# Will this change to a Trainium2 kernel pass its check?

The kernel runs 3 model parts in a row (pythia, phi, minicpm) on the 8 cores of one Trainium2 chip. It is written with Tile and Bass and kept as a source tree under src/, which a build step joins into one file. The check builds it, runs it in the instruction-level simulator with the race detector on, and compares the outputs with a reference. The source before the change passes.

## The change

~~~diff
--- a/src/minicpm/config.py
+++ b/src/minicpm/config.py
@@ -24,12 +24,12 @@
 Q = Chunks((0, 14), (14, 20))
 GATE_UP = Chunks((0, 3), (3, 6), (6, 9), (9, 11), (11, 15), (15, 18), (18, 20))
 GATE_UP_IN = ("filled", "filled", "score", "score", "more", "context", "context")
-DOWN = Chunks((0, 2), (3, 5), (2, 3))
+DOWN = Chunks((0, 2), (2, 4), (4, 5))
 ROW_GC = 0
 ROW_COS = ROW_GC + C
 ROW_SIN = ROW_COS + 32
 ROW_END = ROW_SIN + 32
-WARM = {"queries": 1, "mix": 1, "x2": 3, "shares": 8}
+WARM = {"queries": 1, "mix": 1, "x2": 3, "activation": 4, "hid": 1, "shares": 8}
 ROW_BYTES = 2048
 SHARDS = shards(
     columns=("w_q", "w_kv", "w_o", "w_gate", "w_up"), rows=("w_down",),
--- a/src/minicpm/ffn.py
+++ b/src/minicpm/ffn.py
@@ -5,8 +5,6 @@
 from src.common.reduce import group_sums
 from src.minicpm.config import B, BL, DOWN, EPS, GATE_UP, GW, HW, KT_F, REM
 COLUMNS = ((0, 192), (192, 192), (384, 192), (576, 224))
-REST = "rest"
-PARTS = (REST, range(0, KT_F // 2), range(KT_F // 2, KT_F))
 def _gate_up_bank(k, rows=slice(0, P)):
     return k.whole("gate_up")[rows, 0:448].rearrange("p (j n) -> p j n", j=2)
 def clear_gate_slots(k):
@@ -37,33 +35,20 @@
         for rows, (a, w) in zip(GROUPS, COLUMNS):
             out = _gate_up_bank(k, rows)[:, :, 0:w]
             k.mm(out, k.h2t[:, t, :], GATE_UP.of(k.wg, t, 2)[:, :, a : a + w], start=t == 0)
-def _of_part(columns, part):
-    if part is REST:
-        return columns[..., KT_F * B :]
-    return columns[..., 0 : KT_F * B].rearrange("q ... (p t) -> q ... p t", t=KT_F)[..., part.start : part.stop]
-def gate_up_part(k, tiles, part):
-    for t in tiles:
-        for rows, (a, w) in list(zip(GROUPS, COLUMNS))[-1 if part is REST else 0 :]:
-            weights = GATE_UP.of(k.wg, t, 2)[:, :, a : a + w]
-            k.mm(_of_part(_gate_up_bank(k, rows)[:, :, 0:w], part), k.h2t[:, t, :], _of_part(weights, part))
-def gated_activation(k, part):
-    gu, gz = _gate_up_bank(k), _of_part(k.gz[:], part)
-    gate, up = (_of_part(gu[:, j, :], part) for j in range(2))
-    k.act.activation(gz, gate, ACT.Silu, scale=k.r2[:])
-    return k.dve.scalar_tensor_tensor(_of_part(k.hid[:], part), up, k.r2[:], gz, ALU.mult, ALU.mult)
-def hid_transposes(k, part):
+def gated_activation(k):
+    gu = _gate_up_bank(k)
+    k.act.activation(k.gz[:], gu[:, 0, :], ACT.Silu, scale=k.r2[:])
+    return k.dve.scalar_tensor_tensor(k.hid[:], gu[:, 1, :], k.r2[:], k.gz[:], ALU.mult, ALU.mult)
+def hid_transposes(k):
     banks = [k.whole16("hid", g) for g in range(4)]
     last, rest = GROUPS[3], slice(KT_F * B, KT_F * B + B)
-    if part is REST:
-        k.tr(banks[3][0:REM, rest], k.hid[last, KT_F * B :], k.ident[last, last])
-        k.copy_words("a", k.hidr[:], banks[3][0:REM, rest])
-        return
-    for t in part:
+    k.tr(banks[3][0:REM, rest], k.hid[last, 192:224], k.ident[last, last])
+    for t in range(KT_F):
         for rows, bank in zip(GROUPS, banks):
-            k.tr(bank[rows, B * t : B * t + B], k.hid[rows, t : KT_F * B : KT_F], k.ident[rows, rows])
-    cols = slice(B * part.start, B * part.stop)
+            k.tr(bank[rows, B * t : B * t + B], k.hid[rows, t : 192 : KT_F], k.ident[rows, rows])
     for g, (rows, bank) in enumerate(zip(GROUPS, banks)):
-        k.copy_words("va"[g % 2], k.hidt[rows].rearrange("p t b -> p (t b)")[:, cols], bank[rows, cols])
+        k.copy_words("va"[g % 2], k.hidt[rows].rearrange("p t b -> p (t b)"), bank[rows, 0 : KT_F * B])
+    k.copy_words("a", k.hidr[:], banks[3][0:REM, rest])
 def down_bank(k, half):
     return k.whole("down", half)[:, 0:HW]
 def residual(k):
@@ -75,7 +60,7 @@
         for g in groups:
             at = GW * (g - groups[0]) + HW * half
             k.mm(down_bank(k, half)[GROUPS[g], :], hid, w[:, at : at + HW])
-    for hid, w in ((k.hidr[:], k.wdr[:]), *((k.hidt[:, t, :], DOWN.of(k.wd, t)) for t in range(KT_F - 1))):
+    for hid, w in ((k.hidr[:], k.wdr[:]), *((k.hidt[:, t, :], DOWN.of(k.wd, t)) for t in (0, 1, 4, 2, 3))):
         for half in range(2):
             tile_(hid, w, half)
     for half, letter in enumerate("va"):
@@ -103,11 +88,11 @@
     sum_of_squares(k)
     gate_up(k, (*range(0, 10, 2), *range(1, 10, 2)))
     rms_of_x2(k)
-    for part in PARTS:
-        gate_up_part(k, (*range(10, KD, 2), *range(11, KD, 2)), part)
-        k.activated = gated_activation(k, part)
-    for part in PARTS:
-        hid_transposes(k, part)
+    gate_up(k, (*range(10, KD, 2), *range(11, KD, 2)))
+    k.activated = gated_activation(k)
+    k.wait("activation")
+    hid_transposes(k)
+    k.wait("hid")
     down(k)
     send_shares(k)
     yield
--- a/src/minicpm/plan.py
+++ b/src/minicpm/plan.py
@@ -90,7 +90,7 @@
 }
 BANKS = {
     "whole": (0, 1, 2, 3, 4, 5, 6, 7),
-    "wait": {"queries": 3, "mix": 2, "x2": 0, "shares": 7},
+    "wait": {"queries": 3, "mix": 2, "x2": 0, "activation": 4, "hid": 7, "shares": 7},
     "x": (0, 1),
     "rows": 0,
     "rms": 2,
~~~

## Review

The change merges three gate/up parts into one, reorders the down tiles and adds the waits "activation" on bank 4 and "hid" on bank 7. How does src/minicpm/ffn.py use the banks and the tiles before the change?

~~~text
$ cat -n src/minicpm/ffn.py | sed -n '1,80p'
1	from src.common.base import ACT, ALU, D, KD, P
2	from src.common.exchange import Rows, all_to_all
3	from src.common.norm import inverse_rms, sum_over
4	from src.common.pe import GROUPS
5	from src.common.reduce import group_sums
6	from src.minicpm.config import B, BL, DOWN, EPS, GATE_UP, GW, HW, KT_F, REM
7	COLUMNS = ((0, 192), (192, 192), (384, 192), (576, 224))
8	REST = "rest"
9	PARTS = (REST, range(0, KT_F // 2), range(KT_F // 2, KT_F))
10	def _gate_up_bank(k, rows=slice(0, P)):
11	    return k.whole("gate_up")[rows, 0:448].rearrange("p (j n) -> p j n", j=2)
12	def clear_gate_slots(k):
13	    k.dve.memset(_gate_up_bank(k, slice(0, 96))[:, :, 192:224], 0.0)
14	def _x2t(k, half):
15	    return k.x2t[:, 10 * half : 10 * half + 10]
16	def load_silu_table(k):
17	    k.act.activation(k.gz[:, 0:1], k.mhalf[:, 0:1], ACT.Silu)
18	def square_x2(k):
19	    for half in range(2):
20	        k.act.activation(k.sq2[:, 10 * half : 10 * half + 10], _x2t(k, half), ACT.Square)
21	def apply_g_m(k):
22	    done = []
23	    for odd, lo, hi in ((0, 0, 2), (0, 2, 5), (1, 0, 5), (0, 5, 10), (1, 5, 10)):
24	        tiles = slice(2 * lo + odd, 2 * hi, 2)
25	        gain = k.gmt[:, tiles].unsqueeze(2).to_broadcast([P, hi - lo, B])
26	        done.append(k.mul("v", k.h2t[:, tiles, :], _x2t(k, odd)[:, lo:hi, :], gain))
27	    return done
28	def sum_of_squares(k):
29	    sum_over(k, k.sqs[:], k.sq2[:].rearrange("p t b -> p b t"))
30	def rms_of_x2(k):
31	    acc = k.whole("squares")[:, 0:1]
32	    for rows in GROUPS:
33	        k.mm(acc[rows, :], k.sqs[:], k.ones[:, 0:1], start=True)
34	    inverse_rms(k, k.r2[:], acc, D, EPS)
35	def gate_up(k, tiles):
36	    for t in tiles:
37	        for rows, (a, w) in zip(GROUPS, COLUMNS):
38	            out = _gate_up_bank(k, rows)[:, :, 0:w]
39	            k.mm(out, k.h2t[:, t, :], GATE_UP.of(k.wg, t, 2)[:, :, a : a + w], start=t == 0)
40	def _of_part(columns, part):
41	    if part is REST:
42	        return columns[..., KT_F * B :]
43	    return columns[..., 0 : KT_F * B].rearrange("q ... (p t) -> q ... p t", t=KT_F)[..., part.start : part.stop]
44	def gate_up_part(k, tiles, part):
45	    for t in tiles:
46	        for rows, (a, w) in list(zip(GROUPS, COLUMNS))[-1 if part is REST else 0 :]:
47	            weights = GATE_UP.of(k.wg, t, 2)[:, :, a : a + w]
48	            k.mm(_of_part(_gate_up_bank(k, rows)[:, :, 0:w], part), k.h2t[:, t, :], _of_part(weights, part))
49	def gated_activation(k, part):
50	    gu, gz = _gate_up_bank(k), _of_part(k.gz[:], part)
51	    gate, up = (_of_part(gu[:, j, :], part) for j in range(2))
52	    k.act.activation(gz, gate, ACT.Silu, scale=k.r2[:])
53	    return k.dve.scalar_tensor_tensor(_of_part(k.hid[:], part), up, k.r2[:], gz, ALU.mult, ALU.mult)
54	def hid_transposes(k, part):
55	    banks = [k.whole16("hid", g) for g in range(4)]
56	    last, rest = GROUPS[3], slice(KT_F * B, KT_F * B + B)
57	    if part is REST:
58	        k.tr(banks[3][0:REM, rest], k.hid[last, KT_F * B :], k.ident[last, last])
59	        k.copy_words("a", k.hidr[:], banks[3][0:REM, rest])
60	        return
61	    for t in part:
62	        for rows, bank in zip(GROUPS, banks):
63	            k.tr(bank[rows, B * t : B * t + B], k.hid[rows, t : KT_F * B : KT_F], k.ident[rows, rows])
64	    cols = slice(B * part.start, B * part.stop)
65	    for g, (rows, bank) in enumerate(zip(GROUPS, banks)):
66	        k.copy_words("va"[g % 2], k.hidt[rows].rearrange("p t b -> p (t b)")[:, cols], bank[rows, cols])
67	def down_bank(k, half):
68	    return k.whole("down", half)[:, 0:HW]
69	def residual(k):
70	    for half in range(2):
71	        for g, rows in enumerate(GROUPS):
72	            k.mm(down_bank(k, half)[rows, :], k.own[:, 2 * g + half, :], k.part[:], start=True)
73	def down(k):
74	    def tile_(hid, w, half, groups=range(4)):
75	        for g in groups:
76	            at = GW * (g - groups[0]) + HW * half
77	            k.mm(down_bank(k, half)[GROUPS[g], :], hid, w[:, at : at + HW])
78	    for hid, w in ((k.hidr[:], k.wdr[:]), *((k.hidt[:, t, :], DOWN.of(k.wd, t)) for t in range(KT_F - 1))):
79	        for half in range(2):
80	            tile_(hid, w, half)
~~~

Which order do the main FFN generator, the sharing of results and the waits have before the change?

~~~text
$ cat -n src/minicpm/ffn.py | sed -n '81,140p'
81	    for half, letter in enumerate("va"):
82	        for n, groups in enumerate((range(2), range(2, 4))):
83	            tile_(k.hidt[:, KT_F - 1, :], k.wdl[n][:], half, groups)
84	        k.copy(letter, k.psend[:, HW * half : HW * half + HW], down_bank(k, half))
85	def send_shares(k):
86	    all_to_all(k, k.shares, k.psend[:], "R (g S i) f -> S (R i) (g f)", i=BL, g=len(GROUPS))
87	def sum_shares(k):
88	    for half, letter in enumerate("va"):
89	        acc = k.whole("out", half)[:, 0:HW]
90	        group_sums(k, acc, k.sel4[:], k.shares, HW * half)
91	        k.copy(letter, k.fin[:, HW * half : HW * half + HW], acc)
92	def send_out(k):
93	    rows = Rows.in_groups(k.fin[:], k.rows_of_out, BL)
94	    k.xch.all_to_root(k.xch.flow(), rows.pieces, [k.rows_of_out])
95	def store_out(k):
96	    for half, queue in enumerate((k.sp, k.act)):
97	        rows = slice(B // 2 * half, B // 2 * half + B // 2)
98	        k.xch.store(queue, k.out[rows, :], k.rows_of_out[rows, :])
99	def ffn(k):
100	    square_x2(k)
101	    k.x2_is_here, *_ = apply_g_m(k)
102	    yield
103	    sum_of_squares(k)
104	    gate_up(k, (*range(0, 10, 2), *range(1, 10, 2)))
105	    rms_of_x2(k)
106	    for part in PARTS:
107	        gate_up_part(k, (*range(10, KD, 2), *range(11, KD, 2)), part)
108	        k.activated = gated_activation(k, part)
109	    for part in PARTS:
110	        hid_transposes(k, part)
111	    down(k)
112	    send_shares(k)
113	    yield
114	    k.wait("shares")
115	    sum_shares(k)
116	    send_out(k)
117	    yield
118	    store_out(k)
119	    k.xch.settle()
120	    k.xch.close()
~~~

Which banks does the BANKS table list for gate_up, hid and down, and what else depends on those banks?

~~~text
$ cat -n src/minicpm/plan.py | sed -n '81,150p'
81	    "sqs": held([P, B], "ffn"),
82	    "r2": held([P, 1], "ffn", F32),
83	    "gz": held([P, 224], "mix ffn", F32),
84	    "hid": held([P, 224], "ffn"),
85	    "hidt": held([P, KT_F, B], "ffn"),
86	    "hidr": held([REM, B], "ffn"),
87	    "own": held([P, CORES, B], "mix ffn"),
88	    "psend": held([P, GW], "ffn"),
89	    "fin": held([P, GW], "ffn"),
90	}
91	BANKS = {
92	    "whole": (0, 1, 2, 3, 4, 5, 6, 7),
93	    "wait": {"queries": 3, "mix": 2, "x2": 0, "shares": 7},
94	    "x": (0, 1),
95	    "rows": 0,
96	    "rms": 2,
97	    "w_uk": (1, 2),
98	    "new": 1,
99	    "queries": 2,
100	    "turned": 0,
101	    "absorbed": (0, 1),
102	    "rope": 3,
103	    "keys": (0, 2),
104	    "staging": (((2, 3), (2, 3)), ((2, 3), (0, 1)), ((4, 5), (6, 7)), ((4, 5), (6, 7))),
105	    "position": (6, 7),
106	    "columns": 5,
107	    "received": (3, 0, 1),
108	    "scores": ((0, 1, 2, 3), (4, 5, 6, 7)),
109	    "weights": {(0, 0): (0, 1), (0, 2): (2, 3), (1, 0): (1, 3), (1, 2): (4, 5), (1, 3): (1, 3)},
110	    "context": (0, 2),
111	    "reciprocals": (2, 6),
112	    "heads": (0, 1, 2),
113	    "mix": (0, 1, 3, 4, 7),
114	    "w_o": (2, 6),
115	    "x2": (3, 4),
116	    "gate_up": 1,
117	    "squares": 7,
118	    "hid": (0, 1, 3, 4),
119	    "down": (2, 6),
120	    "out": (0, 1),
121	}
~~~

Where over the whole of src/ are DOWN, WARM, wait, activated, Chunks, w_down and wd read or set?

~~~text
$ grep -rnE 'DOWN|WARM|def wait|\.wait\(|activated|class Chunks|w_down|\.wd\b|wdr' src
src/pythia/config.py:21:    columns=("w_q", "w_k", "w_v", "w_up"), rows=("w_down",), entries=("b_q", "b_k", "b_v", "b_up"), w_o=(PAIRS, None)
src/pythia/config.py:41:WARM = {"x": 6, "statistics": 7, "second gains": 4}
src/pythia/layer.py:18:    TILES, BANKS, SHARDS, WARM = plan.TILES, plan.BANKS, config.SHARDS, config.WARM
src/pythia/loads.py:22:    w_down = k.ins["w_down"].rearrange("(f p) n -> p f n", p=P)
src/pythia/loads.py:27:        halves = [(wdn[:, f : f + NF // 2, :], w_down[:, f : f + NF // 2, a:b]) for f in (0, NF // 2)]
src/common/layer.py:28:        return [self.mm(out, zeros(self, P), moving, start=True) for _ in range(self.WARM[wait])]
src/common/stream.py:35:class Chunks:
src/phi/config.py:32:DOWN_EARLY = 7
src/phi/config.py:35:    columns=("w_q", "w_k", "w_v", "w_up"), rows=("w_down", "w_o"),
src/phi/config.py:40:WARM = {}
src/phi/layer.py:22:    TILES, BANKS, SHARDS, WARM = plan.TILES, plan.BANKS, config.SHARDS, config.WARM
src/phi/plan.py:4:    AHEAD, CUT, DC, DOWN_EARLY, EARLY, E, FL, GW, HL, JT, KC, KS, MIXED, NL, QKV, ROT, ROWS, T, TT, UP, UP_EARLY,
src/phi/plan.py:12:    **{f"wda{j}": held([P, CUT], ("begin" if j < DOWN_EARLY else "up") + " filled") for j in range(JT)},
src/phi/plan.py:13:    **{f"wdb{j}": held([P, D - CUT], ("begin" if j < DOWN_EARLY else "up") + " last") for j in range(JT)},
src/phi/up.py:4:from src.phi.config import DOWN_EARLY, JT, TT, UP
src/phi/up.py:5:from src.phi.loads import residual, w_down, w_v
src/phi/up.py:69:    k.stream.run("phi_down_weights", [*residual(k), *w_v(k), *w_down(k, 0, DOWN_EARLY)])
src/phi/up.py:82:    k.stream.run("phi_more_down_weights", w_down(k, DOWN_EARLY, JT))
src/phi/loads.py:29:def w_down(k, j0, j1):
src/phi/loads.py:30:    down = k.ins["w_down"][:, :].rearrange("(m j) n -> m j n", m=P)
src/phi/out.py:21:    store(0, k.sp, k.heir.activated)
src/minicpm/mix.py:62:    k.wait("mix")
src/minicpm/mix.py:72:    k.wait("x2")
src/minicpm/config.py:27:DOWN = Chunks((0, 2), (3, 5), (2, 3))
src/minicpm/config.py:32:WARM = {"queries": 1, "mix": 1, "x2": 3, "shares": 8}
src/minicpm/config.py:35:    columns=("w_q", "w_kv", "w_o", "w_gate", "w_up"), rows=("w_down",),
src/minicpm/layer.py:24:    TILES, BANKS, SHARDS, WARM = plan.TILES, plan.BANKS, config.SHARDS, config.WARM
src/minicpm/layer.py:44:    def wait(self, name, moving=None):
src/minicpm/plan.py:4:    B, BL, C, DOWN, FL, GATE_UP, GATE_UP_IN, GW, H, HE, HL, HQ, KT_F, KV, NL, Q, QW, REM, ROT, ROW, ROW_END, ST,
src/minicpm/plan.py:16:    **DOWN.tiles("wd", lambda n: [P, n, D], lambda load: "x2 ffn" if load == 1 else "mix ffn"),
src/minicpm/plan.py:18:    "wdr": held([REM, D], "mix ffn"),
src/minicpm/attention.py:83:    k.wait("queries")
src/minicpm/ffn.py:6:from src.minicpm.config import B, BL, DOWN, EPS, GATE_UP, GW, HW, KT_F, REM
src/minicpm/ffn.py:78:    for hid, w in ((k.hidr[:], k.wdr[:]), *((k.hidt[:, t, :], DOWN.of(k.wd, t)) for t in range(KT_F - 1))):
src/minicpm/ffn.py:108:        k.activated = gated_activation(k, part)
src/minicpm/ffn.py:114:    k.wait("shares")
src/minicpm/loads.py:4:    C, DOWN, FL, GATE_UP, GATE_UP_IN, KT_F, Q, QW, ROW_BYTES, ROW_COS, ROW_GC, ROW_SIN,
src/minicpm/loads.py:30:def w_down(k, n):
src/minicpm/loads.py:31:    pieces = lambda t, a, b: [(t[:].rearrange("p t n -> p (t n)"), long_rows(k, "w_down", D, a, b, slice(0, KT_F * P)))]
src/minicpm/loads.py:32:    return DOWN.loads(k.wd, pieces, [n], ROW_BYTES)
(44 lines in all)
~~~

The printed lines show the wd tiles of load 0, 1 and 2, bank 4 shared by hid and x2, and bank 7 by squares and wait. How does minicpm's wait at line 44 build its warm-up?

~~~text
$ cat -n src/minicpm/layer.py | sed -n '1,80p'
1	from src.common.base import BANK, BF16, D, P
2	from src.common.layer import Layer
3	from src.minicpm import config, plan
4	from src.minicpm.attention import context_stage, more, score
5	from src.minicpm.config import B, LATENT, MIXED, QUERIES
6	from src.minicpm.ffn import ffn
7	from src.minicpm.front import absorb, ask, keys, prepare, turn_x
8	from src.minicpm.loads import cache as cache_loads, gate_up, query_weights, rope_keys_of_all, vectors, w_o, w_q
9	from src.minicpm.mix import mix, x2
10	def hand(k):
11	    k.stream.run("minicpm_queries", query_weights(k))
12	def fetch(k):
13	    k.stream.run("minicpm_vectors", [*vectors(k), *w_q(k, 1)])
14	def cache(k):
15	    k.stream.run("minicpm_cache", cache_loads(k, 0, 1))
16	def more_cache(k):
17	    k.stream.run("minicpm_more_cache", [*rope_keys_of_all(k), *cache_loads(k, 2)], k.xch.last_send)
18	def early(k):
19	    k.stream.run("minicpm_early", [w_o(k)])
20	def filled(k):
21	    k.stream.run("minicpm_filled", gate_up(k, "filled"))
22	class MiniCPM(Layer):
23	    NAME = "minicpm"
24	    TILES, BANKS, SHARDS, WARM = plan.TILES, plan.BANKS, config.SHARDS, config.WARM
25	    FLOWS = config.FLOWS
26	    STAGES = {
27	        "hand": hand, "fetch": fetch, "cache": cache, "more_cache": more_cache, "prepare": prepare,
28	        "early": early, "filled": filled, "turn": turn_x, "ask": ask, "absorb": absorb, "keys": keys, "score": score,
29	        "more": more,
30	        "context": context_stage, "mix": mix, "x2": x2, "ffn": ffn,
31	    }
32	    def start(self):
33	        self.banks = [self.bank("whole", [P, BANK], at=n) for n in range(8)]
34	        self.banks16 = [b[:].bitcast(BF16) for b in self.banks]
35	    def receives(self):
36	        self.qrecv, self.kvrecv, self.shares = (self.inbox[0:B, cols] for cols in (QUERIES, LATENT, slice(None)))
37	        self.mrecv = self.inbox[:, MIXED]
38	        self.rows_of_out = self.nc.dram_tensor("minicpm_rows", [B, D], BF16)[:, :]
39	        return [self.inbox[:], self.x2t[:], self.rows_of_out]
40	    def whole(self, purpose, at=None):
41	        return self.banks[self.bank_number(purpose, at)][:]
42	    def whole16(self, purpose, at=None):
43	        return self.banks16[self.bank_number(purpose, at)]
44	    def wait(self, name, moving=None):
45	        return self.idle(self.whole("wait", name), name, moving)
~~~

The grep showed that src/common/layer.py line 28 multiplies zeros with a moving operand, WARM[wait] times. What are its operand shapes?

~~~text
$ cat -n src/common/layer.py | sed -n '1,80p'
1	from src.common.arena import Scope
2	from src.common.base import ACT, ALU, F32, P
3	from src.common.constants import zeros
4	from src.common.exchange import Exchange
5	from src.common.pipeline import Handshake
6	from src.common.stream import Stream
7	class Core:
8	    def __init__(self, tc, arena):
9	        self.tc, self.nc, self.arena = tc, tc.nc, arena
10	        self.stream, self.xch, self.hands = Stream(tc), Exchange(tc, arena), Handshake(tc)
11	        self.shared = Scope(arena, "shared")
12	class Layer(Scope):
13	    def __init__(self, core, ins, out):
14	        super().__init__(core.arena, self.NAME, core.shared)
15	        self.tc, self.nc, self.ins, self.out = core.tc, core.nc, ins, out
16	        self.stream, self.xch, self.hands = core.stream, core.xch, core.hands
17	        nc = core.nc
18	        self.pe, self.act, self.dve, self.pool, self.sp = nc.tensor, nc.scalar, nc.vector, nc.gpsimd, nc.sync
19	        self.start()
20	    def start(self):
21	        pass
22	    def mm(self, out, weights, moving, start=False, stop=True):
23	        return self.pe.matmul(out, weights, moving, start=start, stop=stop, skip_group_check=True)
24	    def tr(self, out, in_, ident=None):
25	        return self.pe.transpose(out, in_, self.ident[:] if ident is None else ident)
26	    def idle(self, out, wait, moving=None):
27	        moving = zeros(self, out.shape[-1]) if moving is None else moving
28	        return [self.mm(out, zeros(self, P), moving, start=True) for _ in range(self.WARM[wait])]
29	    def engine(self, letter):
30	        return {"v": self.dve, "a": self.act, "p": self.pool}[letter]
31	    def copy(self, letter, out, in_):
32	        engine = self.engine(letter)
33	        return (engine.copy if letter == "a" else engine.tensor_copy)(out=out, in_=in_)
34	    def copy_words(self, letter, out, in_):
35	        return self.copy(letter, out.bitcast(F32), in_.bitcast(F32))
36	    def add(self, letter, out, in0, in1):
37	        return self.engine(letter).tensor_tensor(out=out, in0=in0, in1=in1, op=ALU.add)
38	    def mul(self, letter, out, in0, in1):
39	        return self.engine(letter).tensor_tensor(out=out, in0=in0, in1=in1, op=ALU.mult)
40	    def affine(self, letter, out, in_, gain, bias=None):
41	        if letter == "a":
42	            if bias is None:
43	                return self.act.mul(out, in_, gain)
44	            return self.act.activation(out=out, in_=in_, func=ACT.Identity, scale=gain, bias=bias)
45	        add = {} if bias is None else {"op1": ALU.add}
46	        return self.engine(letter).tensor_scalar(out=out, in0=in_, scalar1=gain, scalar2=bias, op0=ALU.mult, **add)
47	    def gelu(self, out, in_, bias):
48	        return self.act.activation(out=out, in_=in_, func=ACT.Gelu_apprx_tanh, bias=bias, scale=1.0)
~~~

The grep showed class Chunks at src/common/stream.py line 35. How do of, tiles and loads map a tile index to a chunk, and does the order of chunks change a size or a start?

~~~text
$ cat -n src/common/stream.py | sed -n '1,80p'
1	from typing import NamedTuple
2	from src.common.arena import held
3	from src.common.order import hold
4	RING, RINGS = 6, 2
5	LANDED = 16
6	class Load(NamedTuple):
7	    tiles: list
8	    pieces: tuple
9	    row: int | None
10	def load(tiles, *pieces, row=None):
11	    return Load(tiles if isinstance(tiles, list) else [tiles], pieces, row)
12	def one_each(tiles, source):
13	    return [load(tile, (tile[:], source(n))) for n, tile in enumerate(tiles)]
14	class Stream:
15	    def __init__(self, tc):
16	        self.tc, self.queue = tc, tc.nc.sync
17	        self.rings = [[tc.alloc_semaphore(f"ring{r}_{i}") for i in range(RING)] for r in range(RINGS)]
18	    def run(self, name, loads, after=None):
19	        done, issued = {}, []
20	        sems, landed = self.rings.pop(0), [0] * RING
21	        self.rings.append(sems)
22	        with self.tc.tile_critical(name=name, done=done):
23	            if after is not None:
24	                hold(self.tc, self.tc.active_crit_inst, after, "stream gate")
25	            for n, (tiles, pieces, row) in enumerate(loads):
26	                slot = n % RING
27	                if len(issued) >= RING:
28	                    self.queue.wait_ge(*issued[-RING])
29	                for there, source in pieces:
30	                    sent = self.queue.dma_start(out=there, in_=source, max_dma_last_dim=row)
31	                    sent.then_inc(sems[slot], LANDED)
32	                    landed[slot] += LANDED
33	                issued.append((sems[slot], landed[slot]))
34	                done[issued[-1]] = tiles
35	class Chunks:
36	    def __init__(self, *cuts):
37	        self.cuts = cuts
38	    @classmethod
39	    def every(cls, n, total):
40	        return cls(*((t, t + n) for t in range(0, total, n)))
41	    def __len__(self):
42	        return len(self.cuts)
43	    def find(self, t):
44	        return next((n, t - a) for n, (a, b) in enumerate(self.cuts) if a <= t < b)
45	    def of(self, tiles, t, dim=1):
46	        n, at = self.find(t)
47	        return tiles[n][(slice(None),) * dim + (at,)]
48	    def tiles(self, name, shape, life, **kw):
49	        lives = life if callable(life) else lambda n: life
50	        return {f"{name}{n}": held(shape(b - a), lives(n), **kw) for n, (a, b) in enumerate(self.cuts)}
51	    def loads(self, tiles, pieces, which=None, row=None):
52	        which = range(len(self.cuts)) if which is None else which
53	        return [load(tiles[n], *pieces(tiles[n], *self.cuts[n]), row=row) for n in which]
54	def apart(queue, *pieces):
55	    for there, source in pieces:
56	        queue.dma_start(out=there, in_=source)
57	def row(vector):
58	    return vector.unsqueeze(0)
59	def rows_by_partition(source, n):
60	    return source.rearrange("(p t) f -> p t f", t=n)
~~~

The grep showed w_down at src/minicpm/loads.py line 30. Which rows of w_down go to the wd, wdl and wdr tiles, and in which stream order are they loaded?

~~~text
$ cat -n src/minicpm/loads.py | sed -n '1,80p'
1	from src.common.base import D, P
2	from src.common.stream import load, one_each, row
3	from src.minicpm.config import (
4	    C, DOWN, FL, GATE_UP, GATE_UP_IN, KT_F, Q, QW, ROW_BYTES, ROW_COS, ROW_GC, ROW_SIN,
5	)
6	def vectors(k):
7	    small = [
8	        (k.rows[:, ROW_COS : ROW_COS + 16], k.ins["cos"][:, :]),
9	        (k.rows[:, ROW_SIN : ROW_SIN + 16], k.ins["sin"][:, :]),
10	        (k.rows[:, ROW_GC : ROW_GC + C], row(k.ins["g_c"][:])),
11	    ]
12	    columns = lambda name: k.ins[name][:].rearrange("(p t) -> p t", p=P)
13	    gains = [(k.gat[:], columns("g_a")), (k.gmt[:], columns("g_m"))]
14	    return [load([k.gat, k.gmt], *gains), load(k.rows, *small)]
15	def long_rows(k, name, width, a, b, rows=slice(None)):
16	    return k.ins[name][rows, :].rearrange("(p t) n -> p (t n)", p=P)[:, a * width : b * width]
17	def w_q(k, n):
18	    return Q.loads(k.wq, lambda t, a, b: [(t[:].rearrange("p t n -> p (t n)"), long_rows(k, "w_q", QW, a, b))], [n])
19	def latents(k, i):
20	    source = k.ins["lat_past"].rearrange("b (p t) c -> b p (t c)", p=P)[i]
21	    return load(k.lat[i], (k.lat[i][:].rearrange("p t c -> p (t c)"), source), row=ROW_BYTES)
22	def rope_keys(k, pair):
23	    source = k.ins["rot_past"][2 * pair : 2 * pair + 2].rearrange("b (p t) r -> (b p) (t r)", t=32)
24	    return load(k.rot[pair], (k.rot[pair][:].rearrange("p t r -> p (t r)"), source))
25	def gate_up(k, stage):
26	    flat = lambda tile, j: tile[:, j].rearrange("p t n -> p (t n)")
27	    pieces = lambda t, a, b: [(flat(t, j), long_rows(k, name, FL, a, b)) for j, name in enumerate(("w_gate", "w_up"))]
28	    which = [n for n, of in enumerate(GATE_UP_IN) if of == stage]
29	    return GATE_UP.loads(k.wg, pieces, which, ROW_BYTES if stage == "context" else None)
30	def w_down(k, n):
31	    pieces = lambda t, a, b: [(t[:].rearrange("p t n -> p (t n)"), long_rows(k, "w_down", D, a, b, slice(0, KT_F * P)))]
32	    return DOWN.loads(k.wd, pieces, [n], ROW_BYTES)
33	def query_weights(k):
34	    w_uk = load(k.wuk, (k.wuk[:], k.ins["w_uk"].rearrange("(p k) h e -> p k (h e)", p=P)))
35	    w_kv = load(k.wkv, (k.wkv[:], k.ins["w_kv"].rearrange("(p t) n -> p t n", p=P)))
36	    return [*w_q(k, 0), w_uk, w_kv]
37	def rope_keys_of_all(k):
38	    return [rope_keys(k, 0), rope_keys(k, 1)]
39	def cache(k, *sequences):
40	    return [latents(k, i) for i in sequences]
41	def w_uv(k):
42	    flat = lambda ap: ap.rearrange("p k h e -> p k (h e)")
43	    return load(k.wuv, (flat(k.wuv[:]), flat(k.ins["w_uv"].rearrange("(p k) h e -> p k h e", p=P))))
44	def w_o(k):
45	    rows = k.ins["w_o"].rearrange("(j q c) n -> q j (c n)", j=4, c=5)
46	    return load(k.wo, (k.wo[:].rearrange("p j c n -> p j (c n)"), rows))
47	def late(k):
48	    rest = load(k.wdr, (k.wdr[:], k.ins["w_down"][KT_F * P :, :]), row=ROW_BYTES)
49	    return [rest, *w_down(k, 0), *w_down(k, 2)]
50	def last(k):
51	    tiles = k.ins["w_down"][0 : KT_F * P, :].rearrange("(p t) n -> p t n", p=P)
52	    halves = one_each(k.wdl, lambda n: tiles[:, KT_F - 1, D // 2 * n : D // 2 * n + D // 2])
53	    return [*w_down(k, 1), *halves]
~~~

The minicpm wait multiplies zeros over a whole bank; late loads wdr, wd0, wd2 and last loads wd1 and wdl, so tiles 0 to 5 are complete. Where does the stage before the FFN use banks 4 and 7, and where do late and last run?

~~~text
$ cat -n src/minicpm/mix.py | sed -n '1,80p'
1	from src.common.base import CORES, F32, P
2	from src.common.exchange import all_gather
3	from src.common.pe import GROUPS
4	from src.minicpm.config import B, HE, HL, NL
5	from src.minicpm.constants import own_slot
6	from src.minicpm.ffn import clear_gate_slots, load_silu_table, residual
7	from src.minicpm.loads import last, late
8	def apply_w_uv(k):
9	    ctx = k.ctxt[:].rearrange("p c i m -> p c (i m)")
10	    parts = [(0, range(HL)), (1, range(3)), (2, range(3, HL))]
11	    for bank, heads in parts:
12	        for c in range(2):
13	            for h in heads:
14	                for j in range(4):
15	                    r = 2 * j + min(bank, 1)
16	                    m, col = CORES * h + r, HE * (h - heads[0])
17	                    out = k.whole("heads", bank)[32 * j : 32 * j + 25, col : col + HE]
18	                    k.mm(out, ctx[:, c, m : m + 121 : 5], k.wuv[:, c, HL * r + h, :], start=h == heads[0] and c == 0)
19	    k.copy("a", k.mixrow[:, 0:NL], k.whole("heads", 0)[:, 0:NL])
20	    k.copy("a", k.mixrow[:, NL + 3 * HE :], k.whole("heads", 2)[:, 0 : 2 * HE])
21	    k.copy("v", k.mixrow[:, NL : NL + 3 * HE], k.whole("heads", 1)[:, 0 : 3 * HE])
22	def send_mix(k):
23	    all_gather(k, k.mrecv, [(k.mrecv, k.mixrow[0::8, :])], "R p f -> S (R p) f")
24	def transpose_mix(k):
25	    dst = k.mixt[:].bitcast(F32).rearrange("p c j (r i) -> p c j r i", r=CORES)
26	    for c in range(5):
27	        k.tr(k.whole16("mix", c)[:, 0:P], k.mrecv[:, c::5])
28	        src = k.whole("mix", c)[:, 0:64].rearrange("p (r j i) -> p j r i", r=CORES, j=4)
29	        k.copy("av"[c % 2], dst[:, c], src)
30	def _half(half):
31	    return slice(NL // 2 * half, NL // 2 * half + NL // 2)
32	def open_w_o(k):
33	    for half in range(2):
34	        k.mm(k.whole("w_o", half)[0:B, 0 : NL // 2], k.ident[0:B, 0:B], k.xs[:, _half(half)], start=True)
35	def apply_w_o(k):
36	    for c in range(5):
37	        for half in range(2):
38	            for j, rows in enumerate(GROUPS):
39	                out = k.whole("w_o", half)[rows, 0 : NL // 2]
40	                k.mm(out, k.mixt[:, c, j, :], k.wo[:, j, c, _half(half)], start=c == 0 and j > 0)
41	    for half, letter in enumerate("va"):
42	        k.copy(letter, k.part[:, _half(half)], k.whole("w_o", half)[:, 0 : NL // 2])
43	def transpose_x2(k):
44	    out = [k.whole("x2", h)[64 * h : 64 * h + B, 0 : 10 * B].rearrange("p (t b) -> p t b", b=B) for h in range(2)]
45	    for n in range(10):
46	        for h in range(2):
47	            t = 2 * n + h
48	            cols = k.part[:, t::10] if t < 10 else k.part[:, t : t + 10 * (B - 1) + 1 - 10 : 10]
49	            k.mm(out[h][0 : cols.shape[1], n, :], cols, k.s4[:], start=n == 0)
50	    k.copy("v", k.x2s[0:31, 0:10], out[0][0:31])
51	    return k.copy("a", k.x2s[0:31, 10:20], out[1][0:31])
52	def send_x2(k):
53	    flat = lambda ap: ap.rearrange("p t b -> p (t b)")
54	    all_gather(k, flat(k.x2t[:]), [(flat(k.x2t[:]), flat(k.x2s[0::2]))], "R p f -> S (R p) f")
55	def mix(k):
56	    own_slot(k)
57	    apply_w_uv(k)
58	    send_mix(k)
59	    k.stream.run("minicpm_late", late(k), k.xch.triggers[-1])
60	    load_silu_table(k)
61	def x2(k):
62	    k.wait("mix")
63	    open_w_o(k)
64	    transpose_mix(k)
65	    apply_w_o(k)
66	    transpose_x2(k)
67	    send_x2(k)
68	    k.stream.run("minicpm_last", last(k), k.xch.triggers[-1])
69	    residual(k)
70	    clear_gate_slots(k)
71	    yield
72	    k.wait("x2")
~~~

The squares accumulator in bank 7 is read by inverse_rms, which ffn.py imports from src/common/norm.py. Which engine reads it before the new wait "hid" overwrites bank 7?

~~~text
$ cat -n src/common/norm.py | sed -n '1,50p'
1	from src.common.base import ACT, ALU, AX
2	def row_stats(k, out, in_):
3	    k.dve.bn_stats(out=out, in_=in_)
4	def mean_and_variance(k, out, triples):
5	    k.dve.bn_aggr(out=out, in_=triples)
6	def two_pass_stats(k, out, in_, junk, acc):
7	    n = in_.shape[-1]
8	    k.act.activation(out=junk, in_=in_, func=ACT.Identity, accum_out=acc[:, 0:1])
9	    k.act.mul(acc[:, 1:2], acc[:, 0:1], -1.0 / n)
10	    k.act.mul(out[:, 1:2], acc[:, 0:1], 1.0 / n)
11	    k.act.activation(out=junk, in_=in_, func=ACT.Square, bias=acc[:, 1:2], accum_out=out[:, 2:3])
12	def inverse_deviation(k, out, variance, by_exp=False):
13	    if by_exp:
14	        k.act.activation(out=out, in_=variance, func=ACT.Ln, bias=k.eps[:])
15	        k.act.activation(out=out, in_=out, func=ACT.Exp, scale=-0.5)
16	    else:
17	        k.act.activation(out=out, in_=variance, func=ACT.Sqrt, bias=k.eps[:], scale=1.0)
18	        k.dve.reciprocal(out=out, in_=out)
19	def normalize_rows(k, out, in_, mean, factor):
20	    k.dve.tensor_scalar(out=out, in0=in_, scalar1=mean, scalar2=factor, op0=ALU.subtract, op1=ALU.mult)
21	def inverse_rms(k, out, squares, width, eps):
22	    n, cols = out.shape[0], out.shape[-1]
23	    k.dve.tensor_scalar(out, squares, 1.0 / width, eps, ALU.mult, ALU.add)
24	    k.pool.tensor_tensor(out, out, k.mhalf[0:n, 0:cols], ALU.pow)
25	def sum_over(k, out, in_):
26	    with k.nc.allow_low_precision("sum of squares, averaged over the model width"):
27	        k.dve.tensor_reduce(out, in_, AX.X, ALU.add)
~~~

DVE then Pool compute r2; DVE reads bank 7. The banks, chunk map and stream loads were read, and no conflict showed in them. This kernel's tr passes no start or stop flag (src/common/layer.py lines 24-25); what pe.transpose does with the written flags was not shown.

## Verdict

1. The change computes gate and up in one pass, activates once, cuts the last two DOWN chunks anew, to (2, 4) and (4, 5), and adds zero matmuls in banks 4 and 7.
2. Down weights: chunk sizes stay 2, 2, 1, so the wd tiles keep shape and life. loads.py passes each cut to long_rows; late loads chunks 0 and 2, last loads chunk 1 and wdl. The order 0, 1, 4, 2, 3, then 5 uses each tile index once, and DOWN.of finds 0 to 4 in the same cuts; 5 comes from wdl.
3. Bank 4: x2 sums there are copied by ACT to x2s (mix.py line 51) before the FFN. The wait stands before the hid transposes, which overwrite it.
4. Bank 7: squares is read by DVE in inverse_rms, before the hid wait in program order. r2, derived from it, feeds the activation. Down uses banks 2 and 6.
5. Gate slots: clear_gate_slots zeroes rows 0 to 95, columns 192 to 223 of both the gate and the up half of bank 1 (bank columns 192 to 223 and 416 to 447), and no gate_up matmul writes there, so the full-width activation reads written values.
6. The risk that weighs most is the written flags in bank 4, set by the zero matmuls. What pe.transpose does with them was not read, so this stays open. Bank 0 already gets the x2 wait before hid transposes, so an overwrite is likely, and the change passes.

Forecast: passes.

## The check

~~~text
tile_stack_pythia_phi_minicpm.py: 47 modules, 2977 lines
Relative error of output 0 in the simulator: 3.905e-03
Relative error of output 1 in the simulator: 5.840e-03
Relative error of output 2 in the simulator: 7.451e-03
1 passed
~~~

## What the pass rests on

The changed kernel passed, with a relative error of 7.451e-03 on output 2. The residual at ffn.py line 57 opens the down banks 2 and 6 before the FFN, so the bank of a zero matmul matters. What does the check report when the hid wait is placed in bank 2?

The choice of bank 7 for the hid wait keeps its zero matmul off live sums. The residual function, called in stage x2, starts the sums in down banks 2 and 6, and down adds to them without start. In bank 2 the zero matmul, with start=True, stands between the two and replaces the first half of the residual by zeros. The kernel should build and run without a race, and output 2 should then lack the residual in half of its columns.

~~~diff
--- a/src/minicpm/plan.py
+++ b/src/minicpm/plan.py
@@ -90,7 +90,7 @@
 }
 BANKS = {
     "whole": (0, 1, 2, 3, 4, 5, 6, 7),
-    "wait": {"queries": 3, "mix": 2, "x2": 0, "activation": 4, "hid": 7, "shares": 7},
+    "wait": {"queries": 3, "mix": 2, "x2": 0, "activation": 4, "hid": 2, "shares": 7},
     "x": (0, 1),
     "rows": 0,
     "rms": 2,
~~~

Wrong values are likely: outputs 0 and 1 should keep relative errors of 3.905e-03 and 5.840e-03, while output 2 should miss the tolerance by far, without a race report, a deadlock or a NaN.

~~~text
tile_stack_pythia_phi_minicpm.py: 47 modules, 2977 lines
Relative error of output 0 in the simulator: 3.905e-03
Relative error of output 1 in the simulator: 5.840e-03
Relative error of output 2 in the simulator: 6.782e-01
E   AssertionError: relative error 6.782134e-01 > 2e-2 in output 2
E   assert 0.6782134472495631 < 0.02
1 failed
~~~

## Why

In src/minicpm/plan.py the changed kernel places the "activation" wait in bank 4 and the "hid" wait in bank 7, while the down sums lie in banks 2 and 6. residual in src/minicpm/ffn.py starts those sums in stage x2, and down later adds to them without start; these waits multiply zeros with start=True over a whole bank. The changed kernel passed, at 7.451e-03 on output 2. With only the "hid" wait moved to bank 2, onto the sums of the first half, output 2 failed at 6.782e-01 and outputs 0 and 1 kept their errors. The runs do not isolate bank 4, the merged activation or the new DOWN chunks. To carry away: the kernel held while no wait's zero matmul wrote to a down bank between residual and down, and gave wrong values when the "hid" wait's zero matmul did, in bank 2.

Read before the verdict: src/minicpm/ffn.py:1-80, src/minicpm/ffn.py:81-140, src/minicpm/plan.py:81-150, src/minicpm/layer.py:1-80, src/common/layer.py:1-80, src/common/stream.py:1-80, src/minicpm/loads.py:1-80, src/minicpm/mix.py:1-80, src/common/norm.py:1-50.
